# Will this change to a Trainium2 kernel pass its check?

The kernel runs 3 model parts in a row (gemma270, modernb, openelm) on the 8 cores of one Trainium2 chip. It is written with Tile and Bass and kept as a source tree under src/, which a build step joins into one file. The check builds it, runs it in the instruction-level simulator with the race detector on, and compares the outputs with a reference. The source before the change passes.

## The change

~~~diff
--- a/src/common/flow.py
+++ b/src/common/flow.py
@@ -113,7 +113,7 @@
                         needs[other.lane] = max(needs.get(other.lane, -1), other.at)
                 if out:
                     for other in LANES:
-                        if other != lane and (block, other) in memory.reader:
+                        if (other != lane or lane != "pe") and (block, other) in memory.reader:
                             last = int(memory.reader[block, other][np.ix_(groups, w)].max())
                             needs[other] = max(needs.get(other, -1), last)
         self.wait(op, {other: at for other, at in needs.items() if at > self.known[lane][other]})
--- a/src/modernb/mlp.py
+++ b/src/modernb/mlp.py
@@ -7,16 +7,21 @@
     nc, pl = k.nc, k.m
     nc.scalar.preload_act_table_set("gelu_apprx_tanh_and_others")
     roots = pl.rs[:].unsqueeze(1).broadcast_to([128, 3, OWN])
-    for i in range(3):
-        gel = pl.gel[i % 2]
+    def project(i):
         for wt, bank, scaled in zip((w.gate, w.up), GATE[i], pl.scaled[i % 2]):
             out = wide(k.arena.bank[bank], [3, OWN])
             for j in range(3):
                 for ch in range(CH):
                     nc.tensor.matmul(out[:, j, :], wt[:, ch, 384 * i + j : 384 * i + 384 : EACH], pl.h2[:, ch, :], start=ch == 0, stop=ch == CH - 1)
             nc.vector.tensor_tensor(scaled[:], out, roots, ALU.mult)
-        nc.scalar.activation(gel[:], pl.scaled[i % 2][0][:], ACT.Gelu_apprx_tanh)
-        nc.vector.tensor_tensor(pl.hid[:, 3 * i : 3 * i + 3, :], gel[:], pl.scaled[i % 2][1][:], ALU.mult)
+        nc.scalar.activation(pl.gel[i % 2][:], pl.scaled[i % 2][0][:], ACT.Gelu_apprx_tanh)
+    def multiply(i):
+        nc.vector.tensor_tensor(pl.hid[:, 3 * i : 3 * i + 3, :], pl.gel[i % 2][:], pl.scaled[i % 2][1][:], ALU.mult)
+    project(0)
+    for i in range(1, 3):
+        project(i)
+        multiply(i - 1)
+    multiply(2)
     nc.scalar.preload_act_table_set("natural_log_exp_and_others")
 def halves(k):
     return [[wide(k.arena.bank[i], [SIDE // 2])[OWN * g : OWN * g + OWN] for i in DOWN] for g in range(2)]
--- a/src/modernb/order.py
+++ b/src/modernb/order.py
@@ -30,18 +30,18 @@
         norm.turn(k, OWN)
         next(asked)
         norm.center(k, HALO)
-        beat(k, 3, 1, 4)
         norm.turn(k, HALO)
+        next(asked)
         norm.residual(k)
         next(keyed), next(asked), next(keyed), next(keyed)
         qkv.values(k, w, 0, 0)
         next(keyed)
         for i in range(2):
             attn.score(k, i)
+            attn.soft(k, i)
         qkv.values(k, w, 0, 1)
         attn.score(k, 2)
-        for i in range(3):
-            attn.soft(k, i)
+        attn.soft(k, 2)
         for i in range(2):
             qkv.values(k, w, 1, i)
         for step in (attn.scale, attn.turn):
--- a/src/modernb/out.py
+++ b/src/modernb/out.py
@@ -18,9 +18,8 @@
         s.wait(nc.vector, s.pe(mm))
         s.wait(nc.tensor, s.dve(nc.vector.tensor_tensor(pl.xb[:], pl.x[:], y, ALU.add)))
         added = s.dve(nc.vector.tensor_tensor(pl.x[:], pl.x[:], y, ALU.add))
+        s.wait(nc.vector, added, norms.sums(k, s, total, pl.xb))
         mlp.seed(k)
-        s.wait(nc.vector, added, norms.sums(k, s, total, pl.xb))
-        beat(k, IDLE, 1, 4)
         mean = total.unsqueeze(1).broadcast_to(every)
         centered = s.dve(nc.vector.scalar_tensor_tensor(pl.c[:], mean, -1.0 / D, pl.x[:], ALU.mult, ALU.add))
         norms.root(k, s, pl.rs[:], squared, c.eps(D, EPS), norms.squares(k, s, squared, pl.c[:], pl.sq[:], [centered]))
--- a/src/modernb/qkv.py
+++ b/src/modernb/qkv.py
@@ -30,6 +30,8 @@
     nc, pl, every = k.nc, k.m, [128, PAIRS, OWN]
     pq, rot = (wide(k.arena.bank[i], every[1:]) for i in QUERY)
     for i in range(PAIRS):
+        if i == 2:
+            yield
         for ch in range(CH):
             nc.tensor.matmul(pq[:, i, :], w.q[:, ch, 128 * i : 128 * i + 128], pl.h[:, ch, HALO:], start=ch == 0, stop=ch == CH - 1)
     nc.scalar.activation(pl.qb[:], pq, ACT.Copy, scale=0.125)
--- a/src/openelm/order.py
+++ b/src/openelm/order.py
@@ -29,7 +29,7 @@
         out.project(k, w)
         flow.witness()
     k.stream.free(k.kpast)
-    k.stream.send(until=w.gate, window=NARROW)
+    k.stream.send(until=w.up, window=NARROW)
     k.x.gather("every", (pl.every[:], pl.send[:], "R p f -> S p R f", {}))
     k.stream.send(behind=[k.x.issued("every")])
     k.x.gather("roots", (pl.roots[:], pl.rs2[:], "R p f -> S p R f", {}))
~~~

## Review

The diff changes the reader condition in src/common/flow.py near line 116, so that only the pe lane skips its own readers while other lanes now also count their own. What does the surrounding code track, and how are needs turned into waits?

~~~text
$ cat -n src/common/flow.py | sed -n '60,139p'
60	            mine = next((n for n, _, user in uses if user == lane), -1)
61	            if mine < number or name in but or self.k.arena.where[name][0] == "psum":
62	                continue
63	            tensor = next(op.tensors[name] for op in self.ops if name in op.tensors)
64	            first, written, user = uses[0]
65	            if written and user == lane:
66	                writes.append(tensor)
67	            elif not any(written and n < mine for n, written, _ in uses):
68	                reads.append(tensor)
69	        return reads, writes
70	    def place(self, ap):
71	        where = self.k.arena.where.get(ap.tensor.name)
72	        assert where, f"{ap.tensor.name} has no place in the arena"
73	        space, base, size = where
74	        width = WIDTH[ap.dtype]
75	        row = size // width
76	        (step, count), *dims = ap.ap
77	        first, at = divmod(ap.offset, row)
78	        last = first + (step // row) * (count - 1) if count > 1 else first
79	        groups = list(range(first // 32, last // 32 + 1))
80	        at = np.array([at])
81	        for step, count in dims:
82	            at = np.unique((at[:, None] + step * np.arange(count if step else 1)[None, :]).ravel())
83	        words = (base + at * width) // 2
84	        if space == "psum":
85	            return groups, sorted({int(w) // 1024 for w in words})
86	        if width == 4:
87	            words = np.concatenate([words, words + 1])
88	        return groups, {int(b): words[words // 512 == b] % 512 for b in np.unique(words // 512)}
89	    def add(self, lane, engine, method, args, kwargs):
90	        op = Op(lane, len(self.order[lane]), engine, method, args, kwargs)
91	        number, memory = len(self.ops), self.memory
92	        self.ops.append(op)
93	        self.order[lane].append(op)
94	        named = [(i == 0, a) for i, a in enumerate(args)] + [(n in ("out", "accum_out"), a) for n, a in kwargs.items()]
95	        operands = [(out, a) for out, a in named if hasattr(a, "tensor") and hasattr(a, "ap")]
96	        needs, placed = {}, []
97	        for out, a in sorted(operands, key=lambda operand: operand[0]):
98	            self.uses.setdefault(a.tensor.name, []).append((number, out, lane))
99	        for out, a in operands:
100	            op.tensors[a.tensor.name] = a.tensor
101	            groups, words = self.place(a)
102	            placed.append((out, groups, words))
103	            if isinstance(words, list):
104	                for other in LANES:
105	                    if other != lane:
106	                        last = max(memory.bank.get((b, g, other), -1) for b in words for g in groups)
107	                        needs[other] = max(needs.get(other, -1), last)
108	                continue
109	            for block, w in words.items():
110	                found = set(np.unique(memory.words(memory.writer, block)[np.ix_(groups, w)]).tolist()) - {-1}
111	                for other in (self.ops[n] for n in found):
112	                    if other.lane != lane or lane != "pe":
113	                        needs[other.lane] = max(needs.get(other.lane, -1), other.at)
114	                if out:
115	                    for other in LANES:
116	                        if other != lane and (block, other) in memory.reader:
117	                            last = int(memory.reader[block, other][np.ix_(groups, w)].max())
118	                            needs[other] = max(needs.get(other, -1), last)
119	        self.wait(op, {other: at for other, at in needs.items() if at > self.known[lane][other]})
120	        for out, groups, words in placed:
121	            if isinstance(words, list):
122	                memory.bank.update({(b, g, lane): op.at for b in words for g in groups})
123	                continue
124	            for block, w in words.items():
125	                table = memory.words(memory.writer, block) if out else memory.words(memory.reader, (block, lane))
126	                table[np.ix_(groups, w)] = number if out else op.at
127	        return op
128	    def wait(self, op, needs):
129	        known = self.known[op.lane]
130	        wanted = {other: self.order[other][at] for other, at in needs.items()}
131	        for other, last in wanted.items():
132	            if not any(o != other and w.known[other] >= last.at for o, w in wanted.items()):
133	                last.marked = True
134	                op.waits.append(last)
135	        for last in wanted.values():
136	            for lane in LANES:
137	                known[lane] = max(known[lane], last.known[lane])
138	        op.known = dict(known) | {op.lane: op.at}
139	    def issue(self):
~~~

In flow.py lines 109-119 writers on the same non-pe lane are already awaited, and the change adds same-lane readers; PSUM operands at lines 103-108 skip the own lane. Lanes and semaphores were not shown. How does issue at line 139 turn op.waits into semaphore waits, and does a self-lane wait count correctly?

~~~text
$ cat -n src/common/flow.py | sed -n '139,218p'
139	    def issue(self):
140	        sems, table, last = self.k.lanes.next(), {}, {}
141	        for op in self.ops:
142	            last.update({(op.lane, name): op for name in op.tensors})
143	        for op in last.values():
144	            op.marked = True
145	        for lane in LANES:
146	            for i, op in enumerate(op for op in self.order[lane] if op.marked):
147	                op.value = i + 1
148	        with self.k.tc.tile_critical(name=self.name, done=table):
149	            for number, op in enumerate(self.ops):
150	                if not op.method:
151	                    reads, writes = (self.unwritten(), []) if op.args else self.outside(number, op.lane, op.kwargs)
152	                    for tensors, nop in ((reads, op.engine.keepalive_nop), (writes, op.engine.clobber_nop)):
153	                        if tensors:
154	                            nop([op.engine.lower_ap(t[:]) for t in tensors])
155	                    continue
156	                for other in op.waits:
157	                    op.engine.wait_ge(sems[other.lane], other.value)
158	                inst = getattr(op.engine, op.method)(*op.args, **op.kwargs)
159	                if op.marked:
160	                    inst.then_inc(sems[op.lane], 1)
161	            for (lane, name), op in last.items():
162	                table.setdefault((sems[lane], op.value), []).append(op.tensors[name][:])
~~~

The flow.py lines above line 60 were not printed, so the lane list, the recorder and the start of the class are still unknown. Which lanes exist, and which calls made through nc are recorded or passed through unrecorded?

~~~text
$ cat -n src/common/flow.py | sed -n '1,60p'
1	import numpy as np
2	from src.common.arena import WIDTH
3	QUEUES = {"tensor": "pe", "scalar": "act", "vector": "dve", "gpsimd": "pool"}
4	LANES = list(QUEUES.values())
5	class Op:
6	    def __init__(self, lane, at, engine, method, args, kwargs):
7	        self.lane, self.at, self.engine, self.method, self.args, self.kwargs = lane, at, engine, method, args, kwargs
8	        self.waits, self.marked, self.value, self.tensors, self.known = [], False, 0, {}, None
9	class Queue:
10	    def __init__(self, flow, lane, engine):
11	        self.flow, self.lane, self.engine = flow, lane, engine
12	    def __getattr__(self, method):
13	        return lambda *args, **kwargs: self.flow.add(self.lane, self.engine, method, args, kwargs)
14	class Recorder:
15	    def __init__(self, flow, nc):
16	        self.nc = nc
17	        for queue, lane in QUEUES.items():
18	            setattr(self, queue, Queue(flow, lane, getattr(nc, queue)))
19	    def __getattr__(self, name):
20	        return getattr(self.nc, name)
21	class Memory:
22	    def __init__(self):
23	        self.writer = {}
24	        self.reader = {}
25	        self.bank = {}
26	    def words(self, table, key):
27	        if key not in table:
28	            table[key] = np.full((4, 512), -1, np.int32)
29	        return table[key]
30	class Flow:
31	    def __init__(self, k, name):
32	        self.k, self.name = k, name
33	        self.ops, self.order, self.memory = [], {lane: [] for lane in LANES}, Memory()
34	        self.known = {lane: dict.fromkeys(LANES, -1) for lane in LANES}
35	        self.uses = {}
36	    def __enter__(self):
37	        assert not self.k.flow, "a flow is open"
38	        self.nc, self.k.flow = Recorder(self, self.k.nc), self
39	        return self
40	    def __exit__(self, *error):
41	        self.k.flow = None
42	        if not error[0]:
43	            self.issue()
44	    def settle(self, lanes, *but):
45	        queues = {lane: queue for queue, lane in QUEUES.items()}
46	        for lane in lanes:
47	            op = Op(lane, len(self.order[lane]), getattr(self.nc.nc, queues[lane]), None, (), {t.name for t in but})
48	            op.known = dict(self.known[lane]) | {lane: op.at}
49	            self.ops.append(op)
50	            self.order[lane].append(op)
51	    def witness(self):
52	        self.settle(("pool",))
53	        self.ops[-1].args = ("all",)
54	    def unwritten(self):
55	        names = [n for n, uses in self.uses.items() if not any(out for _, out, _ in uses) and self.k.arena.where[n][0] != "psum"]
56	        return [next(op.tensors[n] for op in self.ops if n in op.tensors) for n in names]
57	    def outside(self, number, lane, but):
58	        reads, writes = [], []
59	        for name, uses in self.uses.items():
60	            mine = next((n for n, _, user in uses if user == lane), -1)
~~~

Lanes are pe, act, dve and pool (flow.py 3-4). Recorded operations are issued in program order; every self-wait points to an earlier marked operation on the same queue (lines 130-134, 156-160); known then rises (135-138), so a later wait that it covers is dropped (119). The order.py hunk reorders recorded steps. What is the full sequence in src/modernb/order.py and which parts lie inside a flow?

~~~text
$ cat -n src/modernb/order.py | sed -n '1,70p'
1	from src import ahead
2	from src.common.flow import Flow
3	from src.common.pulse import beat
4	from src.common.stream import NARROW
5	from src.gemma import rows
6	from src.gemma.config import GROUPS
7	from src.modernb import attn, enter, mlp, norm, out, qkv
8	from src.modernb.config import HALO, OWN
9	def layer(k):
10	    w = k.mw
11	    a, b = (k.g.tok[g] for g in GROUPS)
12	    enter.receive(k)
13	    handed = k.x.issued("hand")
14	    with Flow(k, "m_ahead"):
15	        ahead.constants(k)
16	        for tokens, banks in ((a, (5, 6)), (b, (2, 3))):
17	            rows.turn(k, tokens, banks)
18	        attn.clear(k)
19	        beat(k, 3, 2, 4)
20	    k.stream.send(behind=[handed])
21	    with Flow(k, "m") as flow:
22	        flow.settle(("act", "dve"), k.m.own, k.m.halo)
23	        flow.settle(("pe",), k.m.own, k.m.halo, w.v, w.o, w.gate, w.up, w.down)
24	        beat(k, 3, 6, 4, k.m.halo[:, :128])
25	        own, halo = norm.stats(k, OWN), norm.stats(k, HALO)
26	        keyed, asked = qkv.keys(k, w), qkv.queries(k, w)
27	        next(own), next(own), next(halo)
28	        norm.center(k, OWN)
29	        next(halo)
30	        norm.turn(k, OWN)
31	        next(asked)
32	        norm.center(k, HALO)
33	        beat(k, 3, 1, 4)
34	        norm.turn(k, HALO)
35	        norm.residual(k)
36	        next(keyed), next(asked), next(keyed), next(keyed)
37	        qkv.values(k, w, 0, 0)
38	        next(keyed)
39	        for i in range(2):
40	            attn.score(k, i)
41	        qkv.values(k, w, 0, 1)
42	        attn.score(k, 2)
43	        for i in range(3):
44	            attn.soft(k, i)
45	        for i in range(2):
46	            qkv.values(k, w, 1, i)
47	        for step in (attn.scale, attn.turn):
48	            for i in range(3):
49	                step(k, i)
50	        attn.mix(k)
51	        beat(k, 3, 1, 4)
52	        out.project(k, w)
53	        mlp.gate(k, w)
54	        mlp.down(k, w)
55	        flow.witness()
56	    k.stream.free(w.k, w.q, w.v, w.o, w.gate, w.up, w.down)
57	    k.stream.send(4, window=NARROW)
~~~

The qkv.py hunk adds a yield before pair 2 of the query matmuls, and the order.py hunk adds an ask before norm.residual. Which tiles and PSUM banks do the generators and values use in src/modernb/qkv.py, and how many yields does each generator hold?

~~~text
$ cat -n src/modernb/qkv.py | sed -n '1,75p'
1	from concourse import mybir
2	from src.common.arena import wide
3	from src.modernb.config import ALL, CH, HALO, KEYS, OWN, PAIRS, QUERY, RUNS, TURNED, VALS
4	ACT = mybir.ActivationFunctionType
5	ALU = mybir.AluOpType
6	def keys(k, w):
7	    nc, pl, both = k.nc, k.m, [128, 2, ALL]
8	    def project(i):
9	        pk = wide(k.arena.bank[KEYS[i]], [2, ALL])
10	        for j in range(2):
11	            at = 128 * (2 * i + j)
12	            for ch in range(CH):
13	                nc.tensor.matmul(pk[:, j, :], w.k[:, ch, at : at + 128], pl.h[:, ch, :], start=ch == 0, stop=ch == CH - 1)
14	        nc.scalar.activation(pl.kb[:, 2 * i : 2 * i + 2, :], pk, ACT.Copy)
15	    def turn(i):
16	        run, rot = slice(2 * i, 2 * i + 2), wide(k.arena.bank[TURNED[i]], [2, ALL])
17	        nc.tensor.matmul(rot, k.turn64[:], pl.kb[:, run, :], start=True, stop=True)
18	        nc.vector.tensor_tensor(pl.kt[:, run, :], pl.kb[:, run, :], pl.cos[:].unsqueeze(1).broadcast_to(both), ALU.mult)
19	        nc.vector.tensor_tensor(pl.ku[:, run, :], rot, pl.sin[:].unsqueeze(1).broadcast_to(both), ALU.mult)
20	        nc.vector.tensor_tensor(pl.k[:, run, :], pl.kt[:, run, :], pl.ku[:, run, :], ALU.add)
21	    project(0)
22	    yield
23	    for i in range(1, RUNS):
24	        project(i)
25	        turn(i - 1)
26	        yield
27	    turn(RUNS - 1)
28	    yield
29	def queries(k, w):
30	    nc, pl, every = k.nc, k.m, [128, PAIRS, OWN]
31	    pq, rot = (wide(k.arena.bank[i], every[1:]) for i in QUERY)
32	    for i in range(PAIRS):
33	        for ch in range(CH):
34	            nc.tensor.matmul(pq[:, i, :], w.q[:, ch, 128 * i : 128 * i + 128], pl.h[:, ch, HALO:], start=ch == 0, stop=ch == CH - 1)
35	    nc.scalar.activation(pl.qb[:], pq, ACT.Copy, scale=0.125)
36	    yield
37	    nc.tensor.matmul(rot, k.turn64[:], pl.qb[:], start=True, stop=True)
38	    nc.vector.tensor_tensor(pl.qt[:], pl.qb[:], pl.cos[:, HALO:].unsqueeze(1).broadcast_to(every), ALU.mult)
39	    nc.vector.tensor_tensor(pl.qu[:], rot, pl.sin[:, HALO:].unsqueeze(1).broadcast_to(every), ALU.mult)
40	    for lo in (0, 64):
41	        part = slice(lo, lo + 64)
42	        nc.vector.tensor_tensor(pl.q[part, :, part], pl.qt[part], pl.qu[part], ALU.add)
43	    yield
44	def values(k, w, tile, i):
45	    nc, pl, bank = k.nc, k.m, k.arena.bank[VALS[tile][i]]
46	    pv = wide(bank, [384])
47	    for ch in range(CH):
48	        nc.tensor.matmul(pv, pl.h[:, ch, 64 * tile : 64 * tile + 128], w.v[:, ch, 384 * i : 384 * i + 384], start=ch == 0, stop=ch == CH - 1)
49	    nc.scalar.activation(pl.v[tile][:, 384 * i : 384 * i + 384], pv, ACT.Copy)
~~~

The diff moves attn.soft against attn.score and qkv.values and puts an ask between norm.turn and norm.residual, and mlp uses GATE. Where are the modernb bank constants and the bodies of these functions?

~~~text
$ grep -rnE '^[A-Z_, ]+ = |arena\.bank|def (score|soft|scale|turn|center|residual|seed|beat|values|project)\b|nc\.tensor\.(matmul|transpose)' src/modernb
src/modernb/norm.py:6:ACT = mybir.ActivationFunctionType
src/modernb/norm.py:7:ALU = mybir.AluOpType
src/modernb/norm.py:18:def center(k, n):
src/modernb/norm.py:21:def turn(k, n):
src/modernb/norm.py:25:        turned = half(k.arena.bank[bank], [len(chunks), n])
src/modernb/norm.py:27:            nc.tensor.transpose(turned[:, i, :], pl.flat[n][:, ch::CH], k.c.ident(n))
src/modernb/norm.py:34:def residual(k):
src/modernb/norm.py:35:    nc, pl, bank = k.nc, k.m, k.arena.bank[RESIDUAL]
src/modernb/norm.py:39:            mm = nc.tensor.transpose(turned[:, ch, :], pl.own[:, ch::CH], k.c.ident(OWN))
src/modernb/config.py:1:D, CH = 768, 6
src/modernb/config.py:2:PAIRS, RUNS = 6, 3
src/modernb/config.py:3:HT, EACH = 9, 3
src/modernb/config.py:4:EPS = 1e-5
src/modernb/config.py:5:OWN, HALO = 64, 128
src/modernb/config.py:6:ALL = OWN + HALO
src/modernb/config.py:7:ROWS_EACH = 8
src/modernb/config.py:8:NORM = {HALO: (4, 0), OWN: (5,)}
src/modernb/config.py:9:RESIDUAL = 6
src/modernb/config.py:10:KEYS, TURNED = (0, 1, 2), (3, 4, 5)
src/modernb/config.py:11:QUERY = (6, 7)
src/modernb/config.py:12:VALS = ((0, 1), (4, 5))
src/modernb/config.py:13:SCORE, TURN = (2, 3, 6), (4, 5, 7)
src/modernb/config.py:14:MIX, OUT, MEAN, SUMS = 0, 5, 6, 4
src/modernb/config.py:15:IDLE = 3
src/modernb/config.py:16:GATE = (0, 1), (2, 3), (0, 1)
src/modernb/config.py:17:DOWN = 7, 5
src/modernb/config.py:18:SIDE = D // 2
src/modernb/mlp.py:4:ACT = mybir.ActivationFunctionType
src/modernb/mlp.py:5:ALU = mybir.AluOpType
src/modernb/mlp.py:13:            out = wide(k.arena.bank[bank], [3, OWN])
src/modernb/mlp.py:16:                    nc.tensor.matmul(out[:, j, :], wt[:, ch, 384 * i + j : 384 * i + 384 : EACH], pl.h2[:, ch, :], start=ch == 0, stop=ch == CH - 1)
src/modernb/mlp.py:22:    return [[wide(k.arena.bank[i], [SIDE // 2])[OWN * g : OWN * g + OWN] for i in DOWN] for g in range(2)]
src/modernb/mlp.py:23:def seed(k):
src/modernb/mlp.py:30:                nc.tensor.matmul(y[g][half][:, ch::CH], pl.xb[:, ch, :], k.c.eye[:, at : at + each], start=ch == 0, stop=False)
src/modernb/mlp.py:37:                nc.tensor.matmul(y[g][half], pl.hid[:, i, :], w.down[:, i, at : at + SIDE // 2], start=False, stop=i == HT - 1)
src/modernb/mlp.py:38:        copy(pl.rows[:, SIDE // 2 * half : SIDE // 2 * (half + 1)], wide(k.arena.bank[DOWN[half]], [SIDE // 2]))
src/modernb/attn.py:5:ACT = mybir.ActivationFunctionType
src/modernb/attn.py:6:ALU = mybir.AluOpType
src/modernb/attn.py:7:AX = mybir.AxisListType
src/modernb/attn.py:8:def score(k, i):
(72 lines in all)
~~~

QUERY is banks 6 and 7, with pq in bank 6, and RESIDUAL is bank 6; queries now yields three times and order.py asks three times, the second ask (pairs 2 to 5 and the Copy) before norm.residual. The reordered steps run in one Flow, m (order.py 21-55). What do stats, center, turn and residual in src/modernb/norm.py read and write?

~~~text
$ cat -n src/modernb/norm.py | sed -n '1,50p'
1	from concourse import mybir
2	from src.common import norms
3	from src.common.arena import half
4	from src.common.order import Section
5	from src.modernb.config import CH, EPS, HALO, NORM, OWN, RESIDUAL
6	ACT = mybir.ActivationFunctionType
7	ALU = mybir.AluOpType
8	def stats(k, n):
9	    nc, c, x, stat = k.nc, k.c, k.m.raw[n], k.m.stat[n]
10	    for i in range(2):
11	        nc.vector.bn_stats(stat[:, 6 * i : 6 * i + 6], x[:, 384 * i : 384 * i + 384])
12	        if i == 0:
13	            yield
14	    nc.vector.bn_aggr(stat[:, 12:14], stat[:, :12].rearrange("p (a b) -> p a b", b=6))
15	    with Section(k, f"m_stats{n}") as s:
16	        norms.root(k, s, stat[:, 14:15], stat[:, 13:14], c.eps(1, EPS)[:n], None)
17	    yield
18	def center(k, n):
19	    stat = k.m.stat[n]
20	    k.nc.vector.tensor_scalar(k.m.flat[n][:], k.m.raw[n][:], stat[:, 12:13], stat[:, 14:15], ALU.subtract, ALU.mult)
21	def turn(k, n):
22	    nc, pl, at = k.nc, k.m, HALO if n == OWN else 0
23	    shares = zip(NORM[n], (range(CH),) if n == OWN else (range(4), range(4, CH)))
24	    for bank, chunks in shares:
25	        turned = half(k.arena.bank[bank], [len(chunks), n])
26	        for i, ch in enumerate(chunks):
27	            nc.tensor.transpose(turned[:, i, :], pl.flat[n][:, ch::CH], k.c.ident(n))
28	        if chunks[0] == 0:
29	            gain = pl.norm[0][:, : len(chunks)].unsqueeze(2).broadcast_to([128, len(chunks), n])
30	            nc.vector.tensor_tensor(pl.h[:, : len(chunks), at : at + n], turned, gain, ALU.mult)
31	        else:
32	            for i, ch in enumerate(chunks):
33	                nc.scalar.activation(pl.h[:, ch, at : at + n], turned[:, i, :], ACT.Copy, scale=pl.norm.cols[:, ch, 0:1])
34	def residual(k):
35	    nc, pl, bank = k.nc, k.m, k.arena.bank[RESIDUAL]
36	    with Section(k, "m_residual") as s:
37	        turned = half(bank, [CH, OWN])
38	        for ch in range(CH):
39	            mm = nc.tensor.transpose(turned[:, ch, :], pl.own[:, ch::CH], k.c.ident(OWN))
40	        s.wait(nc.scalar, s.pe(mm))
41	        s.act(nc.scalar.copy(pl.x[:], turned))
42	        s.ends(pe=[pl.own, k.c.eye, bank], act=[pl.x, bank])
~~~

norm.residual puts its transposes in bank 6 inside a Section named m_residual (norm.py 36-42), after the second ask has copied pair 0 to 5 out of bank 6. What does Section in src/common/order.py do with wait, pe, act and ends when a Flow is open?

~~~text
$ cat -n src/common/order.py | sed -n '1,80p'
1	LANES = ("pe", "act", "dve", "pool", "load")
2	SETS = 2
3	class Lanes:
4	    def __init__(self, tc):
5	        self.sets = [{lane: tc.alloc_semaphore(f"s{i}_{lane}") for lane in LANES} for i in range(SETS)]
6	        self.turn = 0
7	    def next(self):
8	        self.turn += 1
9	        return self.sets[self.turn % SETS]
10	class Section:
11	    def __init__(self, k, name, alone=False):
12	        self.k, self.name, self.alone = k, name, alone
13	        self.count, self.seen, self.table = dict.fromkeys(LANES, 0), {}, {}
14	    def __enter__(self):
15	        if self.k.flow:
16	            return self
17	        self.sems = {"load": self.k.tc.alloc_semaphore(self.name)} if self.alone else self.k.lanes.next()
18	        self.guard = self.k.tc.tile_critical(name=self.name, done=self.table)
19	        self.guard.__enter__()
20	        return self
21	    def __exit__(self, *error):
22	        return None if self.k.flow else self.guard.__exit__(*error)
23	    def mark(self, lane, inst, by=1):
24	        if self.k.flow:
25	            assert lane != "load", "no loads in a flow"
26	            return lane, 0
27	        inst.then_inc(self.sems[lane], by)
28	        self.count[lane] += by
29	        return lane, self.count[lane]
30	    def pe(self, inst):
31	        return self.mark("pe", inst)
32	    def act(self, inst):
33	        return self.mark("act", inst)
34	    def dve(self, inst):
35	        return self.mark("dve", inst)
36	    def pool(self, inst):
37	        return self.mark("pool", inst)
38	    def load(self, inst):
39	        return self.mark("load", inst, 16)
40	    def wait(self, engine, *points):
41	        for lane, n in points:
42	            if self.seen.get((id(engine), lane), 0) < n:
43	                self.seen[id(engine), lane] = n
44	                engine.wait_ge(self.sems[lane], n)
45	    def done(self, point, *tensors):
46	        if self.k.flow:
47	            return
48	        lane, n = point
49	        listed = {t[:].tensor.name: t[:] for t in tensors}
50	        self.table.setdefault((self.sems[lane], n), []).extend(listed.values())
51	    def ends(self, **lanes):
52	        if self.k.flow:
53	            return
54	        for lane in LANES:
55	            if self.count[lane]:
56	                self.done((lane, self.count[lane]), *lanes.pop(lane, ()))
57	        assert not lanes, f"{self.name}: no marks on {list(lanes)}"
~~~

Inside a Flow, Section marks return count 0 and wait and ends do nothing (order.py 15, 24-26, 40-42, 52), so moved s.wait lines in out.py guard nothing there and Flow alone orders. Hazard one: does soft(0) or soft(1), now ahead of values(0,1) and score(2), share a tile or bank with them in src/modernb/attn.py?

~~~text
$ cat -n src/modernb/attn.py | sed -n '1,60p'
1	from concourse import mybir
2	from src.common.arena import half, wide
3	from src.common.order import Section
4	from src.modernb.config import ALL, MIX, PAIRS, SCORE, TURN
5	ACT = mybir.ActivationFunctionType
6	ALU = mybir.AluOpType
7	AX = mybir.AxisListType
8	def score(k, i):
9	    nc, pl = k.nc, k.m
10	    for j in range(2):
11	        ps = wide(k.arena.bank[SCORE[i]], [2, ALL])[:, j, :]
12	        nc.tensor.matmul(ps, k.c.ident(), pl.band[:], start=True, stop=False)
13	        nc.tensor.matmul(ps, pl.q[:, 2 * i + j, :], pl.k[:, 2 * i + j, :], start=False, stop=True)
14	def soft(k, i):
15	    nc, pl, p = k.nc, k.m, k.m.p[i]
16	    low, total = (pl.soft[i][:, j, :] for j in range(2))
17	    ps = wide(k.arena.bank[SCORE[i]], [2, ALL])
18	    nc.vector.tensor_reduce(low, ps, AX.X, ALU.max, negate=True)
19	    for j in range(2):
20	        nc.scalar.activation(p[:, j, :], ps[:, j, :], ACT.Exp, bias=low[:, j : j + 1], accum_out=total[:, j : j + 1])
21	def scale(k, i):
22	    nc, p = k.nc, k.m.p[i]
23	    total, inv = (k.m.soft[i][:, j, :] for j in (1, 2))
24	    nc.vector.reciprocal(inv, total)
25	    for j in range(2):
26	        nc.vector.tensor_scalar(p[:, j, :], p[:, j, :], inv[:, j : j + 1], None, ALU.mult)
27	def turn(k, i):
28	    nc, pl, p = k.nc, k.m, k.m.p[i]
29	    flat = half(k.arena.bank[TURN[i]], [2, 2, 128])
30	    for tile in range(2):
31	        for j in range(2):
32	            nc.tensor.transpose(flat[:, tile, j, :], p[:, j, 64 * tile : 64 * tile + 128], k.c.ident())
33	    copy = nc.vector.tensor_copy if i == 1 else nc.scalar.copy
34	    copy(pl.pt[0][:, 2 * i : 2 * i + 2, :], flat[:, 0])
35	    copy(pl.pt[1][64:, 2 * i : 2 * i + 2, :], flat[64:, 1])
36	def clear(k):
37	    nc, pt = k.nc, k.m.pt[1]
38	    with Section(k, "m_clear") as s:
39	        s.pool(nc.gpsimd.memset(pt[:64], 0.0))
40	        s.ends(pool=[pt])
41	def mix(k):
42	    nc, pl, bank = k.nc, k.m, k.arena.bank[MIX]
43	    with Section(k, "m_mix") as s:
44	        pm = wide(bank, [PAIRS, 128])
45	        for i in range(PAIRS):
46	            for tile in range(2):
47	                mm = nc.tensor.matmul(pm[:, i, :], pl.v[tile][:, 128 * i : 128 * i + 128], pl.pt[tile][:, i, :], start=tile == 0, stop=tile == 1)
48	        made = s.pe(mm)
49	        s.wait(nc.vector, made)
50	        s.wait(nc.scalar, made)
51	        s.dve(nc.vector.tensor_copy(pl.mix[:64], pm[:64, :, :64]))
52	        s.act(nc.scalar.copy(pl.mix[64:], pm[64:, :, 64:]))
53	        s.ends(pe=[*pl.v, *pl.pt, bank], dve=[pl.mix, bank], act=[pl.mix, bank])
~~~

Soft reads score banks 2, 3, 6 and writes pl.p and pl.soft, while values(0,1) uses bank 1, so banks do not meet. Bytes are open: if p or soft share arena bytes with q, k or band, score(2) would read overwritten data, and values(0,1) likewise with h; gel and scaled likewise for mlp. Where in src are they placed?

~~~text
$ grep -rnE '\b(band|scaled|gel|hid|soft|qt|qu|qb|kt|ku|xb|h2)\b.*(\[[0-9A-Z]|tile\(|take|at=|over|put|BF|F32|bf16|f32)' src
src/modernb/mlp.py:18:        nc.scalar.activation(gel[:], pl.scaled[i % 2][0][:], ACT.Gelu_apprx_tanh)
src/modernb/mlp.py:19:        nc.vector.tensor_tensor(pl.hid[:, 3 * i : 3 * i + 3, :], gel[:], pl.scaled[i % 2][1][:], ALU.mult)
src/modernb/plan.py:16:        self.band = const("m_band", [P, ALL])
src/modernb/plan.py:24:        self.kb, self.kt, self.ku = (work("m_" + n, [P, PAIRS, ALL]) for n in ("kb", "kt", "ku"))
src/modernb/plan.py:26:        self.qb, self.qt, self.qu = (work("m_" + n, [P, PAIRS, OWN]) for n in ("qb", "qt", "qu"))
src/modernb/plan.py:30:        self.soft = [work(f"m_soft{i}", [P, 3, 2], F32) for i in range(RUNS)]
src/modernb/plan.py:32:        self.xb = work("m_xb", [P, CH, OWN])
src/modernb/plan.py:35:        self.h2 = work("m_h2", [P, CH, OWN])
src/modernb/plan.py:36:        self.gel = [work(f"m_gel{i}", [P, 3, OWN]) for i in range(2)]
src/modernb/plan.py:37:        self.scaled = [[work(f"m_scaled{i}{j}", [P, 3, OWN], F32) for j in range(2)] for i in range(2)]
src/modernb/plan.py:38:        self.hid = work("m_hid", [P, HT, OWN])
src/modernb/out.py:28:        nc.vector.tensor_tensor(pl.h2[:], pl.c[:], pl.norm2[0].unsqueeze(2).broadcast_to(every), ALU.mult)
src/gemma/kv.py:27:    nc.vector.tensor_tensor(t.kt[:], t.kg[:], t.cos[:].unsqueeze(1).broadcast_to([128, HALVES, n]), ALU.mult)
src/gemma/kv.py:32:    nc.vector.tensor_tensor(t.ks[:], t.kt[:], t.rk[:].unsqueeze(1).broadcast_to([128, HALVES, n]), ALU.mult)
src/gemma/order.py:150:    top[0](), soft[0](), top[1](), soft[1]()
src/gemma/order.py:161:    top[4](B), soft[4](), top[3](B), soft[3]()
src/gemma/order.py:167:    scale[4](), scale[3](), top[2](), turn[4](), soft[2](), turn[3]()
src/gemma/attn.py:53:            v = pl.vals[l][OWNER[kt]][:, kt - OWNER[kt].keys[0], e::2]
src/gemma/plan.py:14:        self.kt = work("g_kt" + s, [P, HALVES, n], F32)
src/gemma/plan.py:15:        self.ku = work("g_ku" + s, [P, HALVES, n], F32)
src/gemma/plan.py:34:        self.qt = work("g_qt" + s, [P, HALVES, HEADS, n])
src/gemma/plan.py:35:        self.qu = work("g_qu" + s, [P, HALVES, HEADS, n])
src/gemma/plan.py:37:        self.gel = [work(f"g_gel{i}" + s, [P, HT // self.g.turns, n]) for i in range(2)]
src/gemma/plan.py:38:        self.hid = work("g_hid" + s, [P, HT, n])
src/openelm/mlp.py:33:        nc.scalar.activation(pl.gate[:], pl.scaled[0][:], ACT.Silu)
src/openelm/mlp.py:34:        nc.vector.tensor_tensor(pl.hid[:, :, :ALL], pl.gate[:], pl.scaled[1][:], ALU.mult)
src/openelm/plan.py:27:        self.rqk, self.qt, self.qu = (work("e_" + n, [P, NT, OWN], F32) for n in ("rqk", "qt", "qu"))
src/openelm/plan.py:45:        self.scaled = [work(f"e_scaled{i}", [P, HT, ALL], F32) for i in range(2)]
src/openelm/plan.py:46:        self.hid = side("e_hid", [P, HT, 32])
~~~

src/modernb/plan.py lines 24 to 38 create p, soft, gel, scaled and hid through work(name, shape), which shows no byte offset, so byte sharing is still open. Where does any file create the m_ names and set openelm's stream windows?

~~~text
$ grep -rnE '\bwork = |def (work|beat|place|send|alloc|tile|take|free)\b|m_(q|k|v|p0|p1|p2|p|kb|kt|ku|qb|qt|qu|h|x|xb|c|sq|band|soft[0-2]?|gel0|gel1|scaled[01]{2}|hid|h2|rows|flat[0-9]*|own)\b|NARROW = |until' src
src/modernb/plan.py:11:        self.own, self.halo = wire("m_own", [OWN, D]), wire("m_halo", [HALO, D])
src/modernb/plan.py:15:        self.q = side("m_q", [P, PAIRS, P])
src/modernb/plan.py:16:        self.band = const("m_band", [P, ALL])
src/modernb/plan.py:22:        self.x = work("m_x", [P, CH, OWN], F32)
src/modernb/plan.py:23:        self.h = work("m_h", [P, CH, ALL])
src/modernb/plan.py:25:        self.k = work("m_k", [P, PAIRS, ALL])
src/modernb/plan.py:27:        self.v = [work(f"m_v{i}", [P, D]) for i in range(2)]
src/modernb/plan.py:28:        self.p = [work(f"m_p{i}", [P, 2, ALL]) for i in range(RUNS)]
src/modernb/plan.py:30:        self.soft = [work(f"m_soft{i}", [P, 3, 2], F32) for i in range(RUNS)]
src/modernb/plan.py:32:        self.xb = work("m_xb", [P, CH, OWN])
src/modernb/plan.py:33:        self.c, self.sq = work("m_c", [P, CH, OWN], F32), work("m_sq", [P, CH, OWN])
src/modernb/plan.py:35:        self.h2 = work("m_h2", [P, CH, OWN])
src/modernb/plan.py:38:        self.hid = work("m_hid", [P, HT, OWN])
src/modernb/plan.py:39:        self.rows = work("m_rows", [2 * OWN, SIDE])
src/gemma/order.py:136:def send(k, l, t):
src/common/flow.py:70:    def place(self, ap):
src/common/stream.py:3:NARROW = 10 * 1024
src/common/stream.py:47:    def send(self, most=None, after=(), behind=(), last=None, window=WINDOW, until=None):
src/common/stream.py:49:        if until:
src/common/stream.py:50:            most = next(i for i, load in enumerate(self.loads) if load.tensor is until) - self.sent + 1
src/common/stream.py:79:    def free(self, *tensors):
src/common/pulse.py:5:def beat(k, bank, count, width=1, behind=None):
src/openelm/order.py:15:    k.stream.send(until=w.o, behind=[sent])
src/openelm/order.py:32:    k.stream.send(until=w.gate, window=NARROW)
src/build.py:181:    def place(name):
~~~

Those lines gave creation calls for the m_ tiles, no offsets, and placed send at src/common/stream.py 47, whose capacity rule stays open. Flow takes its bases from arena.where. It is open whether m_p0 or m_p1 may share bytes with m_q, m_k or m_band, or m_scaled0x with m_scaled1x. How does src/common/arena.py choose bases and when does it let bytes be reused?

~~~text
$ cat -n src/common/arena.py | sed -n '1,80p'
1	from math import prod
2	from concourse import mybir
3	F32, BF16 = mybir.dt.float32, mybir.dt.bfloat16
4	WIDTH = {F32: 4, BF16: 2}
5	P = 128
6	MAP = {
7	    "const": (0, 4 * 1024),
8	    "wire": (4 * 1024, 32 * 1024),
9	    "work": (36 * 1024, 44 * 1024),
10	    "side": (80 * 1024, 18 * 1024),
11	    "cache": (98 * 1024, 10 * 1024),
12	    "ring": (108 * 1024, 99 * 1024 + 512),
13	}
14	PSUM = (2, 3, 1, 1, 1)
15	class Shelf:
16	    def __init__(self, arena, name):
17	        self.arena, self.name = arena, name
18	        first, size = MAP[name]
19	        self.first, self.at, self.end = arena.base + first, arena.base + first, arena.base + first + size
20	    def reopen(self):
21	        self.at = self.first
22	    def put(self, name, shape, dtype=BF16):
23	        size = WIDTH[dtype]
24	        for n in shape[1:]:
25	            size *= n
26	        here = self.at
27	        self.at = here + (size + 31) // 32 * 32
28	        assert self.at <= self.end, f"shelf {self.name} is full at {name}: {self.at - self.end} bytes over"
29	        return self.arena.at(name, shape, dtype, here)
30	class Arena:
31	    def __init__(self, nc):
32	        self.nc = nc
33	        total = max(first + size for first, size in MAP.values())
34	        self.base = (nc.sbuf_base + 63) // 64 * 64
35	        nc.alloc_sbuf_tensor("slab", [P, self.base - nc.sbuf_base + total], mybir.dt.uint8)
36	        self.shelf = {name: Shelf(self, name) for name in MAP}
37	        self.bank = []
38	        self.where = {}
39	        for size in PSUM:
40	            tensor = nc.alloc_psum_tensor(f"psum{len(self.bank)}", [P, 512 * size], F32)
41	            self.where[tensor.name] = "psum", 2048 * len(self.bank), 2048 * size
42	            self.bank += [Bank(tensor, i) for i in range(size)]
43	    def at(self, name, shape, dtype, offset):
44	        tensor = self.nc.alloc_sbuf_tensor_at(name, list(shape), dtype, offset=offset)
45	        self.where[tensor.name] = "sbuf", offset, prod(shape[1:]) * WIDTH[dtype]
46	        return tensor
47	class Bank:
48	    def __init__(self, psum, i):
49	        self.psum, self.first = psum, 512 * i
50	    def __getitem__(self, _):
51	        return self.psum[:]
52	def wide(bank, dims, at=0):
53	    return cut(bank.psum[:, bank.first + at :], dims)
54	def spread(k, rows, chunks, banks):
55	    count, n = chunks.shape[1:]
56	    for i, (bank, copy) in enumerate(zip(banks, (k.nc.vector.tensor_copy, k.nc.scalar.copy))):
57	        flat = wide(k.arena.bank[bank], [count, 64])[:n]
58	        for c in range(count):
59	            k.nc.tensor.matmul(flat[:, c, :], chunks[:, c, :], k.c.eye[:, 64 * i : 64 * i + 64], start=True, stop=True)
60	        part = rows[:, 64 * count * i : 64 * count * i + 64 * count]
61	        copy(part.rearrange("p (d c) -> p d c", c=count), flat.rearrange("p c d -> p d c"))
62	def half(bank, dims):
63	    return cut(bank.psum[:, bank.first : bank.first + 512].bitcast(BF16), dims)
64	def cut(ap, dims):
65	    size = 1
66	    for n in dims:
67	        size *= n
68	    ap = ap[:, :size]
69	    if len(dims) == 1:
70	        return ap
71	    names = "abcde"[: len(dims)]
72	    return ap.rearrange(f"p ({' '.join(names)}) -> p {' '.join(names)}", **dict(zip(names, dims)))
~~~

The arena lines answer the byte question: Shelf.put moves its offset forward for each tile (arena.py 26-29), so m_k, m_p and m_scaled tiles created in sequence do not overlap; reopen in the same file rewinds a shelf, and its callers were not read. The stream capacity rule and the bodies in out.py also stay unread. Does the changed kernel pass with these weighed as open?

## Verdict

1. The change adds same-lane reader waits in Flow, delays the mlp multiplies, moves soft, query and seed steps, drops two beats, and lets openelm send until w.up.
2. Flow: before, a write waited for other lanes' readers; now act, dve and pool also wait for their own. Each target is an earlier operation on the same queue, marked to increment (flow.py 116-119, 132-134, 156-160), so this wait forms no cycle.
3. mlp: scaled[0][1] and gel[0] are read by multiply(0) before project(2) rewrites them. Flow orders these accesses; GATE banks 0 and 1 are ordered across lanes (103-108).
4. Attention: soft(0) and soft(1) use banks 2 and 3, values(0,1) bank 1, score(2) bank 6. Shelf.put advances its offset (arena.py 26-29), so p does not lie over k; q is on another shelf.
5. Queries: three yields match three asks. Bank 6 is copied to qb before residual transposes into it; HALO turning uses banks 4 and 0.
6. out.py: Section waits do nothing within Flow (order.py 24-26, 40-42). Both reads of y precede seed in the diff, and seed's banks 7 and 5 differ from SUMS 4 and MEAN 6.
7. Open: the openelm send to w.up, since load order and ring release were not read, and callers of reopen. The send weighs most, as a blocked load could deadlock; it likely fits, so the kernel likely passes.

Forecast: passes.

## The check

~~~text
tile_stack_gemma270_modernb_openelm.py: 43 modules, 2067 lines
Relative error of output 0 in the simulator: 5.701e-03
Relative error of output 1 in the simulator: 6.704e-03
Relative error of output 2 in the simulator: 7.321e-03
1 passed
~~~

## What the pass rests on

The changed kernel passed with relative errors of at most 7.321e-03, which left unshown what its safety rests on. In the new order multiply(0) stands directly before the vector writes of project(2), and no printed line gives a cross-lane wait that covers its read of scaled[0][1]. Does the kernel still pass once same-lane readers are no longer awaited?

The same-lane reader wait in Flow guards scaled[0][1]: multiply(0) reads it on the vector engine, and the second vector write of project(2) rewrites it soon after. In the old order multiply(1) waited for the Gelu of turn 1, which waited for vector work issued after multiply(0), so the earlier read was already known complete. The delayed multiply loses that chain. With only other lanes' readers counted, no semaphore likely orders the read before the overwrite, and the race detector should report it.

~~~diff
--- a/src/common/flow.py
+++ b/src/common/flow.py
@@ -113,7 +113,7 @@
                         needs[other.lane] = max(needs.get(other.lane, -1), other.at)
                 if out:
                     for other in LANES:
-                        if (other != lane or lane != "pe") and (block, other) in memory.reader:
+                        if other != lane and (block, other) in memory.reader:
                             last = int(memory.reader[block, other][np.ix_(groups, w)].max())
                             needs[other] = max(needs.get(other, -1), last)
         self.wait(op, {other: at for other, at in needs.items() if at > self.known[lane][other]})
~~~

Data race: the race detector likely raises RaceCondition on m_scaled01, between the vector read in multiply(0) and the vector write in project(2) of src/modernb/mlp.py; the build itself should succeed.

~~~text
tile_stack_gemma270_modernb_openelm.py: 43 modules, 2067 lines
E   concourse.bass_interp.WorkerRaceCondition: Worker process crashed during simulation: 1 (exit code 1), 2 (exit code 1), 3 (exit code 1), 4 (exit code 1), 5 (exit code 1), 6 (exit code 1), 7 (exit code 1), 8 (exit code 1)
E   Worker 1 raised bass_rust.RaceCondition: Single-core race (core 0)
E   WRITE(timed_kernel/m_scaled01_243) without proper synchronization with prior op READ(timed_kernel/m_scaled01_243) which is DVE instruction #239, but this WRITE is only synchronized with DVE instructions through #236.
E   Prior Instruction I-4027 : DVE TensorTensor wait:S[s1_dve]>=155 out=[dt.bfloat16@timed_kernel/m_hid_246_set:[[576, 128], [1, 192]]] in=[dt.bfloat16@timed_kernel/m_gel0_240_set:[[192, 128], [1, 192]], dt.float32@timed_kernel/m_scaled01_243_set:[[192, 128], [1, 192]]] op=AluOpType.mult  update:S[s1_dve]++1 layer=timed_kernel
E   Current Instruction I-4069 : DVE TensorTensor wait:S[s1_pe]>=141 out=[dt.float32@timed_kernel/m_scaled01_243_set:[[192, 128], [1, 192]]] in=[dt.float32@psum0_set+512:[[1024, 128], [1, 192]], dt.float32@timed_kernel/m_rs_238_set:[[64, 128], [0, 3], [1, 64]]] op=AluOpType.mult  update:S[s1_dve]++1 layer=timed_kernel
E   Prior READ AP: PhysicalAccessPattern(ap=[[192, 128], [1, 192]], offset=0, dtype=dt.float32, dynamic_ap_info=None, memref='timed_kernel/m_scaled01_243', memsetref='timed_kernel/m_scaled01_243_set', shape_register=None, bass_ap=None)
E   Current WRITE AP: PhysicalAccessPattern(ap=[[192, 128], [1, 192]], offset=0, dtype=dt.float32, dynamic_ap_info=None, memref='timed_kernel/m_scaled01_243', memsetref='timed_kernel/m_scaled01_243_set', shape_register=None, bass_ap=None)
E   Shadow view of prior READ:1889
E   Shadow view of current WRITE:1889
E   Prior Instruction Traceback:
E     File "test_sim_stack_gemma270_modernb_openelm.py", line 1161, in test_tile_stack_gemma270_modernb_openelm
E       _rtest()
E     File "test_sim_stack_gemma270_modernb_openelm.py", line 867, in test_tile_stack_gemma270_modernb_openelm
E       _ret = tile_stack_gemma270_modernb_openelm_kernel(tc, ins, outs)
E     File "src/main.py:12, in tile_stack_gemma270_modernb_openelm_kernel
E       schedule__run(tc, ins, outs)
E     File "src/schedule.py:16, in schedule__run
E       modernb_order__layer(k)
E     File "src/modernb/order.py:21, in modernb_order__layer
E       with common_flow__Flow(k, "m") as flow:
E     File "src/common/flow.py:43, in __exit__
E       self.issue()
E     File "src/common/flow.py:158, in issue
E       inst = getattr(op.engine, op.method)(*op.args, **op.kwargs)
E   Current Instruction Traceback:
E     File "test_sim_stack_gemma270_modernb_openelm.py", line 1161, in test_tile_stack_gemma270_modernb_openelm
E       _rtest()
E     File "test_sim_stack_gemma270_modernb_openelm.py", line 867, in test_tile_stack_gemma270_modernb_openelm
E       _ret = tile_stack_gemma270_modernb_openelm_kernel(tc, ins, outs)
E     File "src/main.py:12, in tile_stack_gemma270_modernb_openelm_kernel
E       schedule__run(tc, ins, outs)
E     File "src/schedule.py:16, in schedule__run
E       modernb_order__layer(k)
E     File "src/modernb/order.py:21, in modernb_order__layer
E       with common_flow__Flow(k, "m") as flow:
E     File "src/common/flow.py:43, in __exit__
E       self.issue()
E     File "src/common/flow.py:158, in issue
E       inst = getattr(op.engine, op.method)(*op.args, **op.kwargs)
E   caused by RuntimeError: in instruction I-4069: OpDebugInfo(OpDebugInfoData { op_name: None, tensorizer_id: None, filename: Some("tile_stack_gemma270_modernb_openelm.py"), lineno: Some(790), bass_funcname: Some("common_flow__Flow.issue"), kernel_name: Some("test_tile_stack_gemma270_modernb_openelm:timed_kernel"), 
E   (The other workers' errors are in this exception's `raised`, and on stderr.)
1 failed
~~~

## Why

In src/modernb/mlp.py, multiply(0) reads m_scaled01 on the vector engine, and project(2) later rewrites that tile on the same engine. In the old order multiply(1) stood before that rewrite and waited for the Gelu of turn 1, whose input the vector engine wrote after multiply(0); in the delayed order multiply(1) comes after the rewrite. The new condition in src/common/flow.py line 116 counts readers on the writer's own lane, except pe, so Flow puts that write behind the read by the dve lane's semaphore. With only this condition put back, the run raised RaceCondition: the write was synchronized with DVE instructions through #236, the read was #239. The delay and the other hunks were not isolated.

The old multiply order passed without same-lane reader waits; the delayed order passed with them and failed without them.

Read before the verdict: src/common/flow.py:60-139, src/common/flow.py:139-218, src/common/flow.py:1-60, src/modernb/order.py:1-70, src/modernb/qkv.py:1-75, src/modernb/norm.py:1-50, src/common/order.py:1-80, src/modernb/attn.py:1-60, src/common/arena.py:1-80.
